# Will this change to a Trainium2 kernel pass its check?

The kernel runs 3 model parts in a row (llama1b, internvit, internlm) on the 8 cores of one Trainium2 chip. It is written with Tile and Bass and kept as a source tree under src/, which a build step joins into one file. The check builds it, runs it in the instruction-level simulator with the race detector on, and compares the outputs with a reference. The source before the change passes.

## The change

~~~diff
--- a/src/common/consts.py
+++ b/src/common/consts.py
@@ -18,7 +18,8 @@
     e.at["mask"] = pool.mark(nc.gpsimd.tensor_copy(out=a.mask[:], in_=low))
 def fixed(e):
     nc, a, dve = e.nc, e.arena, e.dve
-    for place, value in ((a.xnE[:], 0.0), (a.pick[:], 0.0), (a.kT[64:128], 0.0), (a.qT[64:128], 0.0), (a.z[:], 0.0), (a.v[:, :, :, 64:65], 1.0), (a.vecrows[:], 0.0)):
+    e.at["xnE clear"] = dve.mark(nc.vector.memset(a.xnE[:], 0.0))
+    for place, value in ((a.pick[:], 0.0), (a.kT[64:128], 0.0), (a.qT[64:128], 0.0), (a.z[:], 0.0), (a.v[:, :, :, 64:65], 1.0), (a.vecrows[:], 0.0)):
         dve.mark(nc.vector.memset(place, value))
     dve.wait(dve.last())
     e.at["fixed"] = dve.mark(nc.vector.memset(a.kT[64:65], 1.0))
--- a/src/common/exchange.py
+++ b/src/common/exchange.py
@@ -1,23 +1,23 @@
 from src.common.names import ALL
 class Exchange:
     def __init__(self, e):
-        self.e, self.first, self.sent = e, True, []
+        self.e, self.sent = e, []
     def send(self, name, out, src, tensors, after, repeat=None, rearrange=None, **sizes):
         e = self.e
         got, sent = e.gate("got_" + name, tensors[:1]), e.gate("sent_" + name, tensors[1:])
         e.pool.wait(*after, *self.sent[:-3])
-        extra = dict(bir_kernel_barrier=ALL) if self.first else {}
-        self.first = False
         kind = dict(repeat=repeat) if repeat else dict(rearrange=rearrange)
-        e.nc.gpsimd.remote_dma_broadcast_einops(out, src, remote_sem=got.sem, local_sem=sent.sem, sizes=sizes or None, **kind, **extra)
+        e.nc.gpsimd.remote_dma_broadcast_einops(out, src, remote_sem=got.sem, local_sem=sent.sem, sizes=sizes or None, **kind)
         e.at[name, "got"] = got.raise_by(16)
         e.at[name, "sent"] = sent.raise_by(e.nc.gpsimd.remote_dma_broadcast_local_sem_inc)
         self.sent.append(e.at[name, "sent"])
-    def credit(self, name, buffers, after):
+    def hello(self):
+        self.credit("hello", [], [], bir_kernel_barrier=ALL)
+    def credit(self, name, buffers, after, **how):
         e = self.e
         gate, said = e.gate("credit_" + name, []), e.gate("said_" + name, [])
         e.pool.wait(*after)
-        word = e.nc.gpsimd.remote_sem_update_broadcast(gate.sem, said.sem, replica_group_size=8, release=buffers)
+        word = e.nc.gpsimd.remote_sem_update_broadcast(gate.sem, said.sem, replica_group_size=8, release=buffers, **how)
         e.at[name] = gate.raise_by(word.ins.remote_sem_inc())
         e.at[name, "sent"] = said.raise_by(word.ins.local_sem_inc())
 
--- a/src/common/places.py
+++ b/src/common/places.py
@@ -5,7 +5,7 @@
 TOP = SLOT * SLOTS
 LATE = (TOP + 96448, TOP + 104640)
 PLAN = {
-    "hE": (SLOT * NOW, [128, 8, 768], BF),
+    "hE": (SLOT * NOW, [128, 4, 8, 256], BF),
     "ident": (TOP, [128, 128], BF),
     "mask": (TOP + 256, [128, 128], BF),
     "pick": (TOP + 512, [128, 208], BF),
@@ -39,7 +39,7 @@
     "pT": (TOP + 37408, [128, 2, 6, 4, 128], BF),
     "xE": (TOP + 49696, [128, 2048], BF),
     "xnE": (TOP + 53792, [128, 2048], BF),
-    "hsE": (TOP + 57888, [128, 48, 16], BF),
+    "hsE": (TOP + 57888, [128, 64, 16], BF),
     "part": (TOP + 49696, [128, 3, 2048], BF),
     "recvA": (TOP + 61984, [128, 3, 2048], BF),
     "recvB": (TOP + 74272, [128, 3, 2048], BF),
--- a/src/llama/attention.py
+++ b/src/llama/attention.py
@@ -2,6 +2,7 @@
 from src.common.stream import view
 from src.common.rows import BY_ROWS
 from src.llama.config import ATTENTION as C
+from src.llama.config import DIRECT
 def scores(e, t):
     softmax.scores(e, C, t, [e.at["heads", t], e.at["mask"], e.at["fixed"]])
 def maxima(e, t):
@@ -22,8 +23,8 @@
     mix.columns(e, C, t)
 def output(e, t):
     a = e.arena
-    part = a.part[:, t % 3, :]
-    mix.output(e, C, t, view(e.stream.tensor("w_o"), [2, 2048]), part, [e.stream.mark["w_o"]], [e.at[f"o{t - 3}" if t > 2 else "hE", "sent"]])
+    part, last = a.part[:, t % 3, :], [f"o{t - 3}"] if t > 2 else [f"hE{u}" for u in range(DIRECT, C.tiles)]
+    mix.output(e, C, t, view(e.stream.tensor("w_o"), [2, 2048]), part, [e.stream.mark["w_o"]], [e.at[name, "sent"] for name in last])
     if t == C.tiles - 1:
         e.stream.release("w_o", e.at["1part", t, "pe"])
     if t < 3:
--- a/src/llama/config.py
+++ b/src/llama/config.py
@@ -1,5 +1,5 @@
 from src.common.config import Attention
 TILES, WIDTH = 6, 2048
-DIRECT = 3
+DIRECT = 2
 ATTENTION = Attention("1", 4, TILES, True, 3 * ("adaa",) + 3 * ("aaaa",), q="qT", k="kT", v="v", p="pT", mix="mix", mixT="mixT", small="small", reads=512, inv=16)
 
--- a/src/llama/early.py
+++ b/src/llama/early.py
@@ -2,32 +2,34 @@
 from src.common.names import AF, CORES, OP
 from src.common.norm import inv_rms, over_rms
 from src.common.turn import columns
-from src.llama.config import DIRECT, WIDTH
-ROWS = slice(0, 48)
+from src.llama.config import DIRECT, TILES, WIDTH
+ROWS = slice(0, 16 * (TILES - DIRECT))
 def load(e):
     g, a = e.nc.gpsimd, e.arena
     gate = e.gate("early", [a.xE])
+    x = e.ins["llama1b_x"][128 * DIRECT :, :].rearrange("(s c j) f -> c s j f", c=CORES, j=16)
     for arm in g.switch_core_id(n=512):
-        first = 128 * DIRECT + 48 * (arm.logical % CORES)
-        g.dma_start(out=a.xE[ROWS, :], in_=e.ins["llama1b_x"][first : first + 48, :]).then_inc(gate.sem, 16)
+        g.dma_start(out=a.xE[ROWS, :], in_=x[arm.logical % CORES]).then_inc(gate.sem, 16)
     e.at["early"] = gate.raise_by(16)
 def norm(e, _=0):
     nc, a, act = e.nc, e.arena, e.act
     ss, rs = a.small[ROWS, 46:47], a.small[ROWS, 47:48]
-    act.wait(e.at["early"], e.at["fixed"])
+    act.wait(e.at["early"], e.at["xnE clear"])
     squared = act.mark(nc.scalar.activation(out=a.xnE[ROWS, :], in_=a.xE[ROWS, :], func=AF.Square, scale=WIDTH**-0.5, accum_out=ss))
     e.at["normedE"] = over_rms(e, a.xE, a.xnE, rs, ROWS, 0, inv_rms(e, rs, ss, squared, ROWS))
 def spread(e, _=0):
     nc, a, dve, g = e.nc, e.arena, e.dve, vectors.gain(e, "llama1b_g_a")
     dve.wait(e.at["llama1b_g_a"])
+    n = ROWS.stop
     def evacuate(b, k0, turned):
         dve.wait(turned)
         src = b.b[:].rearrange("p (k j) -> p j k", k=8)[:, ROWS, :]
-        gain = g[:, k0 : k0 + 8].unsqueeze(1).broadcast_to([128, 48, 8])
+        gain = g[:, k0 : k0 + 8].unsqueeze(1).broadcast_to([128, n, 8])
         return dve.mark(nc.vector.tensor_tensor(out=a.hsE[:, :, k0 : k0 + 8], in0=src, in1=gain, op=OP.mult))
     last = columns(e, a.xnE, slice(0, 128), 16, e.at["normedE"], evacuate)
-    e.exchange.send("hE", a.hE[:], a.hsE[:].rearrange("p j k -> p (j k)"), [a.hE, a.hsE], [last], repeat="R p f -> S p R f")
+    for s in range(TILES - DIRECT):
+        src = a.hsE[:, 16 * s : 16 * s + 16, :].rearrange("p j k -> p (j k)")
+        e.exchange.send(f"hE{DIRECT + s}", a.hE[:, s], src, [a.hE, a.hsE], [last], repeat="R p f -> S p R f")
 def turned(e, t, k):
-    first = 128 * (t - DIRECT)
-    return e.arena.hE[:].rearrange("p r (j k) -> p (r j) k", k=16)[:, first : first + 128, k]
+    return e.arena.hE[:, t - DIRECT].rearrange("p r (j k) -> p (r j) k", k=16)[:, :, k]
 
--- a/src/llama/front.py
+++ b/src/llama/front.py
@@ -34,7 +34,7 @@
 def tokens(e, t, k):
     if t < DIRECT:
         return e.arena.xT[:, t % 2, k, :], e.at["xT", t, k // 8]
-    return early.turned(e, t, k), e.at["hE", "got"]
+    return early.turned(e, t, k), e.at[f"hE{t}", "got"]
 def queries(e, t, part=slice(0, 16)):
     pe, wq = e.pe, view(e.stream.tensor("w_q"), [16, 256])
     if part.start == 0:
--- a/src/llama/middle.py
+++ b/src/llama/middle.py
@@ -3,14 +3,14 @@
 from src.common.names import AF, AXIS, OP
 from src.common.norm import EPS, inv_rms, over_rms
 from src.common.turn import scaled, turn
-from src.llama.config import WIDTH
+from src.llama.config import DIRECT, WIDTH
 def own(e, half):
     return e.arena.own1 if half else e.arena.own0
 def load(e, pid, half):
     nc, dst = e.nc, own(e, half)
     gate = e.gate(f"own{half}", [dst])
     if half:
-        e.sp.wait(e.at["qkv", 2])
+        e.sp.wait(e.at["qkv", DIRECT - 1])
     for c in range(2):
         for s in range(4):
             r, t = 64 * c + 16 * s, 3 * half + min(s, 2)
--- a/src/llama/plan.py
+++ b/src/llama/plan.py
@@ -1,5 +1,5 @@
 from src.common.stream import blocks, features, view
-FIRST = 5
+FIRST = 4
 def loads(ins):
     w = lambda name: ins["llama1b_w_" + name]
     x = lambda t: (("x", t), lambda s: [(s[:, 0:2048], ins["llama1b_x"][128 * t : 128 * t + 128, :])])
@@ -8,7 +8,6 @@
         ("w_q", lambda s: [(view(s, [16, 256])[:, 8 * i : 8 * i + 8], features(w("q")[:, :], 16)[:, 8 * i : 8 * i + 8]) for i in range(2)]),
         x(1),
         ("w_kv", lambda s: [(view(s, [16, 64], 1024 * i), features(w(c)[:, :], 16)) for i, c in enumerate("kv")]),
-        x(2),
         ("w_o", lambda s: [(view(s, [2, 2048]), blocks(w("o")[:, :]))]),
     ]
     for c, j in (("gate", 0), ("gate", 2), ("up", 0), ("up", 2), ("gate", 4), ("up", 4), ("gate", 6), ("up", 6)):
--- a/src/orders.py
+++ b/src/orders.py
@@ -1,5 +1,5 @@
 ATTENTION1 = """
-    F0 N0 w5 y0 w2 P0 f0 z0 F1 k0 R0 f1 Q1 h0 H0 F2 R1 f2 S0 h1 Q2 D0 H1 R2 M0 S1 D1 T0 t0 Q3 h2 H2 M1 V0 R3 S2 X0 h3 D2 T1 t1 Q4 M2
+    F0 N0 w5 P0 y0 f0 z0 w2 F1 k0 R0 f1 Q1 h0 H0 R1 S0 h1 Q2 D0 H1 R2 M0 S1 D1 T0 t0 Q3 h2 H2 M1 V0 R3 S2 X0 h3 D2 T1 t1 Q4 M2
     V1 H3 R4 W0 X1 T2 t2 h4 W1 V2 S3 X2 H4 D3 W2 S4 D4 q5 M3 k5 R5 T3 t3 h5 A0 H5 M4 C0 V3 E0 T4 B0 t4 X3 S5 D5 V4 W3 M5 X4 T5 t5
     W4 V5 a0 X5 c0 W5 b0 d0 p0 G1"""
 HIDDEN = "g2 g3 u2 p2 u3 p3 A1 C1 E1 g4 B1 g5 u4 p4 u5 p5 g6 g7 u6 p6 u7 p7 I0 I1 I2 I3 I4 s0 I5 s1 I6 s2 s3 I7"
--- a/src/schedule.py
+++ b/src/schedule.py
@@ -13,9 +13,10 @@
     vectors.load_gains(e, ["llama1b_g_a"], e.nc.scalar)
     rotary.load(e, 0, 3, e.nc.scalar)
     early.load(e)
-    warm.start(e, 12)
+    warm.start(e, 9)
     e.nc.scalar.preload_act_table_set(steps.EXP)
     consts.fill(e)
+    e.exchange.hello()
     consts.fixed(e)
     e.sp.wait(e.at["queued"])
     e.stream.want(*loads[1 : plan.FIRST])
@@ -29,7 +30,7 @@
     e.y = rank0.buffers(nc, BF)
     queues = {mybir.EngineType.SP, mybir.EngineType.Activation}
     with tc.manual_schedule(engines=queues):
-        with section(e, "main", ["load31", "load32", "load33", *in_flight("r0", "r2")]):
+        with section(e, "main", ["load30", "load31", "load32", *in_flight("r0", "r2")]):
             held = start(e)
             pid = nc.sync.partition_id()
             steps.run_early(e, orders.ATTENTION1 + " " + orders.HIDDEN, pid, held)
--- a/src/steps.py
+++ b/src/steps.py
@@ -37,11 +37,11 @@
 def after_early(e, step, pid, held):
     if step == "k0":
         consts.picker(e)
-    elif step == "F2":
+    elif step == "Q1":
         rotary.load(e, 3, 6, e.nc.sync)
         vectors.load_biases(e)
         vectors.load_gains(e, [n for n in vectors.GAINS if n != "llama1b_g_a"], e.nc.sync)
-        more(e, held, 1, e.at["hE", "got"])
+        more(e, held, 1, e.at["hE5", "got"])
         middle.load(e, pid, 0)
         more(e, held, 2)
     elif step == "Q2":
~~~

## Review

The diff takes the early exchange, with hE, hsE and the early rows, from three to four tiles. The name DIRECT and the keys hE, xnE, hsE, fixed and qkv stand in the diff. Which lines of src/ read or write these names, and does any old key "hE" or ("qkv", 2) remain?

~~~text
$ grep -rnE 'hE|xnE|hsE|"fixed"|"qkv"|DIRECT|exchange|FIRST|"early"|\bNOW\b|SLOTS|hello|credit' src
src/llama/config.py:3:DIRECT = 3
src/llama/tail.py:20:    e.exchange.send(f"l{i}", a.recvL[:, lo:hi, :], a.partL[:, lo:hi, :], [a.recvL, a.partL], [e.at["left", hi, q] for q in range(2)], **rows.BY_ROWS)
src/llama/tail.py:65:    e.exchange.send(f"r{lo}", a.recvR[:, lo:hi, :], part[:, s : s + hi - lo, :], [a.recvR, part], after, **rows.BY_ROWS)
src/llama/front.py:7:from src.llama.config import DIRECT, TILES, WIDTH
src/llama/front.py:26:        dve.wait(turned, e.at["llama1b_g_a"], e.at.get(("qkv", t - 2)))
src/llama/front.py:35:    if t < DIRECT:
src/llama/front.py:37:    return early.turned(e, t, k), e.at["hE", "got"]
src/llama/front.py:56:    e.at["qkv", t] = pe.mark(ins)
src/llama/front.py:58:        e.stream.release("w_q", e.at["qkv", t])
src/llama/front.py:59:        e.stream.release("w_kv", e.at["qkv", t])
src/llama/front.py:61:            e.stream.join(slot, e.at["qkv", t])
src/llama/front.py:62:    act.wait(e.at["qkv", t], e.at.get(("rs", t)), e.at.get(("turned", t - 2)))
src/llama/front.py:63:    rs = a.small[:, 8 + t : 9 + t] if t < DIRECT else 1.0
src/llama/early.py:5:from src.llama.config import DIRECT, WIDTH
src/llama/early.py:9:    gate = e.gate("early", [a.xE])
src/llama/early.py:11:        first = 128 * DIRECT + 48 * (arm.logical % CORES)
src/llama/early.py:13:    e.at["early"] = gate.raise_by(16)
src/llama/early.py:17:    act.wait(e.at["early"], e.at["fixed"])
src/llama/early.py:18:    squared = act.mark(nc.scalar.activation(out=a.xnE[ROWS, :], in_=a.xE[ROWS, :], func=AF.Square, scale=WIDTH**-0.5, accum_out=ss))
src/llama/early.py:19:    e.at["normedE"] = over_rms(e, a.xE, a.xnE, rs, ROWS, 0, inv_rms(e, rs, ss, squared, ROWS))
src/llama/early.py:27:        return dve.mark(nc.vector.tensor_tensor(out=a.hsE[:, :, k0 : k0 + 8], in0=src, in1=gain, op=OP.mult))
src/llama/early.py:28:    last = columns(e, a.xnE, slice(0, 128), 16, e.at["normedE"], evacuate)
src/llama/early.py:29:    e.exchange.send("hE", a.hE[:], a.hsE[:].rearrange("p j k -> p (j k)"), [a.hE, a.hsE], [last], repeat="R p f -> S p R f")
src/llama/early.py:31:    first = 128 * (t - DIRECT)
src/llama/early.py:32:    return e.arena.hE[:].rearrange("p r (j k) -> p (r j) k", k=16)[:, first : first + 128, k]
src/llama/plan.py:2:FIRST = 5
src/llama/attention.py:6:    softmax.scores(e, C, t, [e.at["heads", t], e.at["mask"], e.at["fixed"]])
src/llama/attention.py:26:    mix.output(e, C, t, view(e.stream.tensor("w_o"), [2, 2048]), part, [e.stream.mark["w_o"]], [e.at[f"o{t - 3}" if t > 2 else "hE", "sent"]])
src/llama/attention.py:35:    e.exchange.send(f"o{t}", dst[:, t % 3 : t % 3 + 1, :], a.part[:, t % 3 : t % 3 + 1, :], [dst, a.part], after, **BY_ROWS)
src/llama/middle.py:13:        e.sp.wait(e.at["qkv", 2])
src/llama/middle.py:60:        e.exchange.send(name, dst[:, :, 384 * c : 384 * c + 384], a.hs[:, half, ks, :].rearrange("p k n -> p (k n)"), [dst, a.hs], [last, *loaded], repeat="R p f -> S p R f")
src/internvit/down.py:18:    e.exchange.send(f"m{lo}", recv[:, at : at + hi - lo, :], a.partM[:, s : s + hi - lo, :], [recv, a.partM], after, **BY_ROWS)
src/internvit/spread.py:13:            e.exchange.send(name, dst[:, :, part], src[:, ks, :].rearrange("p k n -> p (k n)"), [dst, src], [marks[-1][1], *after], repeat="R p f -> S p R f")
src/internvit/project.py:31:    bias = vectors.bias(e, "internvit_b_" + "qkv"[i])
src/internvit/plan.py:4:    qkv = lambda s: [(view(s, [8, 384])[:, :, 128 * i : 128 * i + 128], features(w(c), 8)) for i, c in enumerate("qkv")]
src/internvit/attention.py:21:    e.exchange.send(f"o2{lo}", a.recv2[:, lo:hi, :], a.part2[:, lo:hi, :], [a.recv2, a.part2], after, **BY_ROWS)
src/schedule.py:21:    e.stream.want(*loads[1 : plan.FIRST])
src/schedule.py:22:    return loads[plan.FIRST :]
src/internlm/down.py:7:    e.exchange.send("x4", a.y4[:], src, [a.y4, a.y1], [e.at["y1", 0], e.at["hid free"]], rearrange="R i (S n) -> S (R i) n", S=8)
src/internlm/down.py:29:    e.exchange.send(f"d4{side}", recv[:], part[:].rearrange("p m n -> p (m n)"), [recv, part], marks, rearrange="R p (S f) -> S p R f", S=8)
(60 lines in all)
~~~

The grep showed 40 of 60 lines, with none from src/common, so the question of old keys stays open there. front.py:61 joins a slot on the mark ("qkv", t), on which w_q and w_kv are released too, and front.py:35-63 branches on DIRECT. Which slots are released and joined in front.py?

~~~text
$ cat -n src/llama/front.py | sed -n '1,75p'
1	from src.common import vectors
2	from src.common.stream import view
3	from src.common.names import AF
4	from src.common.norm import inv_rms
5	from src.common.turn import scaled, turn
6	from src.llama import early
7	from src.llama.config import DIRECT, TILES, WIDTH
8	def factors(e, t):
9	    nc, a, act = e.nc, e.arena, e.act
10	    x, ss = e.stream.tensor(("x", t))[:, 0:WIDTH], a.small[:, t : t + 1]
11	    act.wait(e.stream.mark["x", t])
12	    e.at["squared", t] = act.mark(nc.scalar.activation(out=a.junk[:], in_=x, func=AF.Square, scale=WIDTH**-0.5, accum_out=ss))
13	    e.at["rs", t] = inv_rms(e, a.small[:, 8 + t : 9 + t], ss, e.at["squared", t])
14	    release(e, t)
15	def release(e, t):
16	    if ("squared", t) in e.at and ("x turned", t) in e.at:
17	        e.stream.release(("x", t), e.at["x turned", t], e.at["squared", t])
18	def columns(e, t):
19	    a, pe, dve = e.arena, e.pe, e.dve
20	    x, loaded = e.stream.tensor(("x", t))[:, 0:WIDTH], e.stream.mark["x", t]
21	    block, g = x.rearrange("p (f k) -> p k f", k=16), vectors.gain(e, "llama1b_g_a")
22	    for h in range(2):
23	        b = e.banks.next(pe)
24	        pe.wait(loaded, e.at["ident"])
25	        turned = turn(e, b, [block[:, 8 * h + k, :] for k in range(8)])
26	        dve.wait(turned, e.at["llama1b_g_a"], e.at.get(("qkv", t - 2)))
27	        out, ks = a.xT[:, t % 2, 8 * h : 8 * h + 8, :], slice(8 * h, 8 * h + 8)
28	        b.free, e.at["xT", t, h] = scaled(e, out, b.b[:].rearrange("p (k n) -> p k n", n=128), g[:, ks])
29	    e.at["x turned", t] = turned
30	    release(e, t)
31	def project(e, t):
32	    queries(e, t)
33	    keys_values(e, t)
34	def tokens(e, t, k):
35	    if t < DIRECT:
36	        return e.arena.xT[:, t % 2, k, :], e.at["xT", t, k // 8]
37	    return early.turned(e, t, k), e.at["hE", "got"]
38	def queries(e, t, part=slice(0, 16)):
39	    pe, wq = e.pe, view(e.stream.tensor("w_q"), [16, 256])
40	    if part.start == 0:
41	        e.at["q", t] = e.banks.next(pe)
42	    for k in range(16)[part]:
43	        x, ready = tokens(e, t, k)
44	        pe.wait(ready, e.stream.mark["w_q", k // 8])
45	        e.nc.tensor.matmul(out=e.at["q", t].f[:, 0:256], lhsT=x, rhs=wq[:, k, :], start=k == 0, stop=k == 15)
46	def queries_first(e, t):
47	    queries(e, t, slice(0, 8))
48	def queries_last(e, t):
49	    queries(e, t, slice(8, 16))
50	def keys_values(e, t):
51	    nc, a, pe, act = e.nc, e.arena, e.pe, e.act
52	    b, wkv = e.at["q", t], view(e.stream.tensor("w_kv"), [2, 16, 64])
53	    pe.wait(e.stream.mark["w_kv"])
54	    for k in range(16):
55	        ins = nc.tensor.matmul(out=b.f[:, 256:384], lhsT=tokens(e, t, k)[0], rhs=wkv[:, :, k, :], start=k == 0, stop=k == 15)
56	    e.at["qkv", t] = pe.mark(ins)
57	    if t == TILES - 1:
58	        e.stream.release("w_q", e.at["qkv", t])
59	        e.stream.release("w_kv", e.at["qkv", t])
60	        for slot in (10, 11):
61	            e.stream.join(slot, e.at["qkv", t])
62	    act.wait(e.at["qkv", t], e.at.get(("rs", t)), e.at.get(("turned", t - 2)))
63	    rs = a.small[:, 8 + t : 9 + t] if t < DIRECT else 1.0
64	    e.at["qk", t] = act.mark(nc.scalar.activation(out=a.qk[:, t % 2], in_=b.f[:, 0:320], func=AF.Copy, scale=rs))
65	    b.free = e.at["v", t] = act.mark(nc.scalar.activation(out=a.v[:, t, 0, 0:64], in_=b.f[:, 320:384], func=AF.Copy, scale=rs))
~~~

The diff reshapes and enlarges hE and widens hsE, and the earlier grep hid src/common. Which tiles of places.py lie over the bytes of hE and of the widened hsE, and what are SLOT, NOW and SLOTS?

~~~text
$ cat -n src/common/places.py | sed -n '1,80p'
1	from math import prod
2	from src.common.names import BF, F32
3	SLOT, SLOTS = 8192, 12
4	NOW = 10
5	TOP = SLOT * SLOTS
6	LATE = (TOP + 96448, TOP + 104640)
7	PLAN = {
8	    "hE": (SLOT * NOW, [128, 8, 768], BF),
9	    "ident": (TOP, [128, 128], BF),
10	    "mask": (TOP + 256, [128, 128], BF),
11	    "pick": (TOP + 512, [128, 208], BF),
12	    "cols": (TOP + 928, [128, 8], F32),
13	    "gains": (TOP + 960, [128, 80], BF),
14	    "z": (TOP + 1312, [128, 2, 4, 65], BF),
15	    "small": (TOP + 2368, [128, 48], F32),
16	    "eps": (TOP + 2560, [128, 1], F32),
17	    "small2": (TOP + 112832, [128, 64], F32),
18	    "biased": (TOP + 113088, [128, 128], BF),
19	    "bias49": (TOP + 113344, [128, 32], BF),
20	    "half": (TOP + 113408, [128, 1], F32),
21	    "x1": (TOP + 2592, [128, 2048], F32),
22	    "own0": (TOP + 10784, [128, 2048], BF),
23	    "own1": (TOP + 86560, [128, 2048], BF),
24	    "y0": (TOP + 10784, [128, 2048], BF),
25	    "xn": (TOP + 14880, [128, 1024], BF),
26	    "junk": (TOP + 14880, [128, 2048], BF),
27	    "xn2": (TOP + 14880, [128, 1024], BF),
28	    "brow": (TOP + 16928, [33, 1024], BF),
29	    "hs": (TOP + 18976, [128, 2, 16, 48], BF),
30	    "vecrows": (TOP + 18976, [128, 128], BF),
31	    "hs2a": (TOP + 18976, [128, 8, 32], BF),
32	    "hs2b": (TOP + 19488, [128, 8, 48], BF),
33	    "hs3a": (TOP + 20256, [128, 8, 16], BF),
34	    "hs3b": (TOP + 20512, [128, 8, 64], BF),
35	    "hs4": (TOP + 21536, [128, 8, 16], BF),
36	    "blank": (TOP + 22048, [128, 512], BF),
37	    "hTA": (TOP + 22048, [128, 8, 768], BF),
38	    "silu": (TOP + 34336, [128, 2, 384], F32),
39	    "pT": (TOP + 37408, [128, 2, 6, 4, 128], BF),
40	    "xE": (TOP + 49696, [128, 2048], BF),
41	    "xnE": (TOP + 53792, [128, 2048], BF),
42	    "hsE": (TOP + 57888, [128, 48, 16], BF),
43	    "part": (TOP + 49696, [128, 3, 2048], BF),
44	    "recvA": (TOP + 61984, [128, 3, 2048], BF),
45	    "recvB": (TOP + 74272, [128, 3, 2048], BF),
46	    "xT": (TOP + 86560, [128, 2, 16, 128], BF),
47	    "qkT": (TOP + 94752, [128, 5, 768], BF),
48	    "v": (TOP + 102432, [128, 6, 1, 65], BF),
49	    "qk": (TOP + 103232, [128, 2, 5, 64], F32),
50	    "rot_a": (TOP + 105792, [128, 5, 64], F32),
51	    "rot_b": (TOP + 107072, [128, 5, 64], F32),
52	    "turned": (TOP + 108352, [128, 2, 5, 64], BF),
53	    "trig": (TOP + 109632, [128, 3, 6, 32], BF),
54	    "mix": (TOP + 110784, [128, 2, 4, 64], BF),
55	    "mixT": (TOP + 111808, [128, 2, 2, 128], BF),
56	    "hTB": (TOP + 37408, [128, 8, 768], BF),
57	    "hid": (TOP + 49696, [128, 8, 768], BF),
58	    "partL": (TOP + 61984, [128, 5, 1024], BF),
59	    "recvL": (TOP + 72224, [128, 5, 1024], BF),
60	    "recvR": (TOP + 22048, [128, 7, 1024], BF),
61	    "flat": (TOP + 91680, [128, 1024], BF),
62	    "h2Ta": (TOP + 36384, [128, 8, 256], BF),
63	    "h2Tb": (TOP + 40480, [128, 8, 384], BF),
64	    "v2": (TOP + 46624, [128, 5, 2, 65], BF),
65	    "v2T": (TOP + 47936, [128, 640], BF),
66	    "mix2": (TOP + 47936, [128, 2, 2, 64], BF),
67	    "mix2T": (TOP + 48448, [128, 2, 1, 128], BF),
68	    "q2T": (TOP + 82464, [128, 2, 640], BF),
69	    "k2T": (TOP + 85024, [128, 2, 640], BF),
70	    "p2T": (TOP + 66080, [128, 2, 5, 2, 128], BF),
71	    "part2": (TOP + 36384, [128, 5, 1024], BF),
72	    "recv2": (TOP + 72224, [128, 5, 1024], BF),
73	    "wo2": (TOP + 87584, [128, 1024], BF),
74	    "partR": (TOP + 89632, [128, 2, 1024], BF),
75	    "x1b": (TOP + 87584, [128, 1024], F32),
76	    "h3Ta": (TOP + 93728, [128, 8, 128], BF),
77	    "h3Tb": (TOP + 36384, [128, 8, 512], BF),
78	    "hid2": (TOP + 82464, [128, 4, 640], BF),
79	    "recvM": (TOP + 46624, [128, 1, 1024], BF),
80	    "partM": (TOP + 61984, [128, 5, 1024], BF),
~~~

front.py:57-61 releases w_q and w_kv and joins slots 10 and 11 on ("qkv", 5). places.py puts hE at 8192 x 10 = 81920; 4 x 8 x 256 x 2 = 16384 bytes end at TOP = 98304. hsE grows to 57888 + 2048 = 59936, inside part[2] (57888 to 61984). Open hazards: part overwrites, slot counts, barrier order, the SP wait. The diff passes a list of hE marks into mix.output: what does mix.output wait for?

~~~text
$ cat -n src/common/mix.py | sed -n '1,60p'
1	from src.common.matmul import share
2	from src.common.names import OP
3	from src.common.turn import turn
4	def values(e, c, t, ready=(), free=()):
5	    nc, a, pe, dve = e.nc, e.arena, e.pe, e.dve
6	    p, v, n = getattr(a, c.p), getattr(a, c.v), t + 1 if c.causal else c.tiles
7	    b = e.banks.next(pe)
8	    pe.wait(e.at[c.tag + "exp", t], e.at.get((c.tag + "masked", t)), *ready)
9	    for h in range(c.heads):
10	        for r in range(n):
11	            ins = nc.tensor.matmul(out=b.f[:, 65 * h : 65 * h + 65], lhsT=p[:, t % 2, r, h, :], rhs=v[:, r, h % v.shape[2], :], start=r == 0, stop=r == n - 1)
12	    e.at[c.tag + "values", t] = pe.mark(ins)
13	    o = b.f[:, 0 : 65 * c.heads].rearrange("p (h n) -> p h n", h=c.heads)
14	    at = c.inv + c.heads * (t % 2)
15	    inv = getattr(a, c.small)[:, at : at + c.heads].unsqueeze(2)
16	    dve.wait(e.at[c.tag + "values", t], e.at.get((c.tag + "mix", t - 2)))
17	    dve.wait(dve.mark(nc.vector.reciprocal(out=inv, in_=o[:, :, 64:65])), e.at.get((c.tag + "mixT", t - 2)), *free)
18	    halves, heads = (lambda x: x.rearrange("p (e j) n -> p e j n", e=2)), getattr(a, c.mix)[:, t % 2].rearrange("p (j e) n -> p e j n", e=2)
19	    b.free = e.at[c.tag + "mix", t] = dve.mark(nc.vector.tensor_tensor(out=heads, in0=halves(o[:, :, 0:64]), in1=halves(inv).broadcast_to([128, 2, c.heads // 2, 64]), op=OP.mult))
20	def columns(e, c, t):
21	    a, dve, mix, mixT = e.arena, e.dve, getattr(e.arena, c.mix), getattr(e.arena, c.mixT)
22	    b = e.banks.next(e.pe)
23	    e.pe.wait(e.at[c.tag + "mix", t])
24	    n = c.heads // 2
25	    e.at[c.tag + "mixT", t] = turn(e, b, [mix[:, t % 2, 2 * j : 2 * j + 2, :] for j in range(n)])
26	    dve.wait(e.at[c.tag + "mixT", t], e.at.get((c.tag + "part", t - 2, "pe")))
27	    b.free = e.at[c.tag + "mixed", t] = dve.mark(dve.copy(mixT[:, t % 2], b.b[:, 0 : 128 * n].rearrange("p (j n) -> p j n", j=n)))
28	def output(e, c, t, wo, part, ready=(), free=()):
29	    mixT = getattr(e.arena, c.mixT)
30	    e.pe.wait(e.at[c.tag + "mixed", t], *ready)
31	    for q, lane in enumerate(c.out_lanes[t]):
32	        cols = slice(512 * q, 512 * q + 512)
33	        pairs = [(mixT[:, t % 2, j, :], wo[:, j, cols]) for j in range(c.heads // 2)]
34	        e.at[c.tag + "part", t, "pe"], e.at[c.tag + "part", t, q] = share(e, pairs, part[:, cols], e.act if lane == "a" else e.dve, free)
~~~

The diff moves the SP work from step F2 to Q1 and rewrites ATTENTION1. Which function does each step letter run, and what does more() wait on before it loads?

~~~text
$ cat -n src/steps.py | sed -n '1,80p'
1	from src.common import consts, rank0, vectors, warm
2	from src.internlm import down as lm_down
3	from src.internlm import fold as lm_fold
4	from src.internlm import front as lm_front
5	from src.internlm import tail as lm_tail
6	from src.internlm import up as lm_up
7	from src.internvit import attention as iv_attention
8	from src.internvit import down as iv_down
9	from src.internvit import fold as iv_fold
10	from src.internvit import front as iv_front
11	from src.internvit import middle as iv_middle
12	from src.internvit import project as iv_project
13	from src.internvit import tail as iv_tail
14	from src.internvit import up as iv_up
15	from src.llama import attention, early, front, hidden, middle, rotary, tail
16	EARLY = {
17	    "N": early.norm, "P": early.spread, "F": front.columns, "f": front.factors, "Q": front.project, "q": front.queries, "y": front.queries_first, "z": front.queries_last, "k": front.keys_values, "R": rotary.products,
18	    "h": rotary.sums, "H": rotary.heads, "S": attention.scores, "D": attention.maxima, "J": attention.maxima_first, "K": attention.maxima_last,
19	    "M": attention.max_rows, "T": attention.weights, "t": attention.mask, "V": attention.values, "X": attention.columns, "W": attention.output,
20	    "A": middle.residual, "C": middle.factors, "E": middle.scale, "B": middle.spread, "G": lambda e, j: hidden.run(e, 0, j), "I": lambda e, j: hidden.run(e, 1, j),
21	    "g": lambda e, j: hidden.gate(e, 0, j), "u": lambda e, j: hidden.up(e, 0, j), "p": lambda e, j: hidden.multiply(e, 0, j), "w": warm.keep,
22	    "a": lambda e, j: hidden.part(e, 0, j, "gate", range(8)), "b": lambda e, j: hidden.part(e, 0, j, "gate", range(8, 16)),
23	    "c": lambda e, j: hidden.part(e, 0, j, "up", range(8)), "d": lambda e, j: hidden.part(e, 0, j, "up", range(8, 16)), "s": lm_fold.run,
24	}
25	LATE = {
26	    "L": tail.left, "a": tail.sum_left, "n": iv_front.norm, "p": iv_front.spread, "R": lambda e, i: (tail.right(e, 2 * i), tail.right(e, 2 * i + 1)), "r": tail.right, "c": tail.right_piece, "Y": tail.sum_right,
27	    "Q": iv_project.run, "v": iv_project.value_rows, "S": iv_attention.scores, "D": iv_attention.maxima, "M": iv_attention.max_rows,
28	    "T": iv_attention.weights, "V": iv_attention.values, "X": iv_attention.columns, "W": iv_attention.output,
29	    "e": iv_middle.early, "N": iv_middle.norm, "P": iv_middle.spread, "U": iv_up.run, "G": iv_down.run, "Z": iv_tail.run,
30	    "b": rank0.part, "w": warm.keep, "s": lm_fold.run, "y": lm_front.norm, "z": lm_front.spread, "K": lm_up.run, "J": lm_down.run, "O": lm_tail.run,
31	}
32	EXP, LN_EXP, GELU = "exp_and_others", "natural_log_exp_and_others", "gelu_apprx_tanh_and_others"
33	def more(e, held, n, *marks):
34	    e.sp.wait(*marks)
35	    e.stream.want(*held[:n])
36	    del held[:n]
37	def after_early(e, step, pid, held):
38	    if step == "k0":
39	        consts.picker(e)
40	    elif step == "F2":
41	        rotary.load(e, 3, 6, e.nc.sync)
42	        vectors.load_biases(e)
43	        vectors.load_gains(e, [n for n in vectors.GAINS if n != "llama1b_g_a"], e.nc.sync)
44	        more(e, held, 1, e.at["hE", "got"])
45	        middle.load(e, pid, 0)
46	        more(e, held, 2)
47	    elif step == "Q2":
48	        consts.bias_rows(e)
49	    elif step == "W0":
50	        vectors.turn_biases(e)
51	    elif step == "A0":
52	        more(e, held, 1, e.at["o2", "got"])
53	    elif step == "B0":
54	        more(e, held, 2, e.at["h0", "got"])
55	        middle.load(e, pid, 1)
56	    elif step == "B1":
57	        more(e, held, len(held), e.at["h1", "got"])
58	    elif step == "W5":
59	        attention.send(e, 3)
60	        e.pool.wait(e.stream.mark["w_gate", 4])
61	        attention.send(e, 4)
62	        attention.send(e, 5)
63	        more(e, held, 3, e.at["o5", "got"])
64	        through = [lane.last() for lane in (e.pe, e.act, e.dve, e.pool)]
65	        e.stream.join(12, *through)
66	        e.stream.join(13, *through)
67	    elif step == "I0":
68	        tail.clear(e)
69	        iv_fold.load(e, 0, [e.at["columns", 1]])
70	    elif step == "I3":
71	        iv_fold.run(e, 0)
72	        iv_fold.load(e, 1, [e.at["fold", 0]])
73	    elif step == "s1":
74	        iv_fold.run(e, 1)
75	    elif step == "s3":
76	        lm_fold.release(e, 0)
77	    elif step == "I7":
78	        e.at["hTB free"] = e.pe.last()
79	        e.nc.scalar.preload_act_table_set(LN_EXP)
80	SENDS = {
~~~

Still open from the diff: plan.FIRST drops to 4, one load goes, and front.py:61 calls stream.join on slots 10 and 11. How does src/common/stream.py give loads to slots, and what frees a slot?

~~~text
$ cat -n src/common/stream.py | sed -n '1,80p'
1	SHARING = 26
2	class Stream:
3	    def __init__(self, e, tensors, now):
4	        self.e, self.tensors, self.gates = e, tensors, {}
5	        self.queue, self.free, self.slot_of, self.mark, self.n = [], [(s, ()) for s in range(now)], {}, {}, 0
6	        self.touched = set()
7	    def want(self, *loads):
8	        self.queue += loads
9	        self.feed()
10	    def feed(self):
11	        e = self.e
12	        while self.queue and self.free:
13	            key, parts = self.queue.pop(0)
14	            s, marks = self.free.pop(0)
15	            self.n += 1
16	            e.sp.wait(*marks)
17	            if self.n > SHARING or s not in self.gates:
18	                self.gates[s] = e.gate(f"load{self.n:02d}", [self.tensors[s]])
19	            gate = self.gates[s]
20	            how = {} if key[0] == "x" or key in ("w_q", "w_kv", "w_o") else dict(max_dma_last_dim=2048)
21	            for i, (out, src) in enumerate(parts(self.tensors[s])):
22	                if i and key == "w_q":
23	                    gate = e.gate(f"load{self.n:02d}b", [self.tensors[s]])
24	                e.nc.sync.dma_start(out=out, in_=src, **how).then_inc(gate.sem, 16)
25	                self.mark[key] = self.mark[key, i] = gate.raise_by(16)
26	            self.slot_of[key] = s
27	            self.touched.add(s)
28	    def tensor(self, key):
29	        self.touched.add(self.slot_of[key])
30	        return self.tensors[self.slot_of[key]]
31	    def release(self, key, *marks):
32	        self.free.append((self.slot_of[key], marks))
33	        self.feed()
34	    def join(self, slot, *marks):
35	        self.free.append((slot, marks))
36	        self.feed()
37	def view(slot, shape, at=0):
38	    n = 1
39	    for s in shape:
40	        n *= s
41	    names = "abcd"[: len(shape)]
42	    return slot[:, at : at + n].rearrange(f"p ({' '.join(names)}) -> p {' '.join(names)}", **dict(zip(names, shape)))
43	def features(w, k):
44	    return w.rearrange("(p k) n -> p k n", k=k)
45	def blocks(w):
46	    return w.rearrange("(k p) n -> p k n", p=128)
~~~

steps.py shows a SP wait in more(), and stream.py reuses a slot gate up to load 26 (SHARING). mix.py:34 gives the free marks to share, imported from src/common/matmul.py; stream.py frees slots first in, first out. Where do the four hE sent marks end up, and which engine waits for them before part is written?

~~~text
$ cat -n src/common/matmul.py | sed -n '1,30p'
1	from src.common.names import AF, OP
2	HALF = 0.5
3	def chain(e, out, pairs, start=True, stop=True):
4	    last = len(pairs) - 1
5	    for i, (lhsT, rhs, *marks) in enumerate(pairs):
6	        e.pe.wait(*marks)
7	        ins = e.nc.tensor.matmul(out=out, lhsT=lhsT, rhs=rhs, start=start and i == 0, stop=stop and i == last)
8	    return e.pe.mark(ins)
9	def share(e, pairs, dst, lane, free=(), scale=None):
10	    rows = dst.shape[0]
11	    b = e.banks.next(e.pe)
12	    done = chain(e, b.f[0:rows, 0 : dst.shape[1]], pairs)
13	    lane.wait(done, *free)
14	    b.free = lane.mark(lane.copy(dst, b.f[0:rows, 0 : dst.shape[1]], scale))
15	    return done, b.free
16	def product(e, gate, up, silu, out, view, free_silu=(), free_out=()):
17	    nc, act, dve = e.nc, e.act, e.dve
18	    (bg, mg), (bu, mu) = gate, up
19	    act.wait(mg, *free_silu)
20	    m = act.mark(nc.scalar.activation(out=silu, in_=bg.f[:, 0:384], func=AF.Tanh, scale=0.5))
21	    dve.wait(m)
22	    bg.free = dve.mark(nc.vector.scalar_tensor_tensor(out=silu, in0=silu, scalar=1.0, in1=bg.f[:, 0:384], op0=OP.add, op1=OP.mult))
23	    dve.wait(mu, bg.free, *free_out)
24	    bu.free = dve.mark(nc.vector.tensor_mul(out=out, in0=view(bu.f[:, 0:384]), in1=view(silu)))
25	    return bu.free
~~~

The diff replaces the wait on "fixed" in early.norm by "xnE clear" and puts hello between fill and fixed. In consts.py, which engine writes eps, ident, vecrows and pick, and who marks them?

~~~text
$ cat -n src/common/consts.py | sed -n '1,60p'
1	from src.common.names import AXIS, OP
2	from src.common.norm import EPS
3	MASKED = -float(2**30)
4	def diagonal(nc, out, in_, pattern, fill=0.0, op=OP.is_equal, base=0):
5	    return nc.gpsimd.affine_select(out=out, in_=in_, pattern=pattern, compare_op=op, fill=fill, base=base, channel_multiplier=1)
6	def fill(e):
7	    nc, a, pool = e.nc, e.arena, e.pool
8	    one, low, dig = a.x1[:, 0:128], a.x1[:, 128:256], a.x1[:, 256:384].rearrange("p (i b) -> p i b", b=8)
9	    nc.gpsimd.memset(one, 1.0)
10	    e.at["queued"] = pool.mark(nc.gpsimd.memset(low, 0.0))
11	    pool.wait(e.at["queued"])
12	    e.at["dig"] = pool.mark(diagonal(nc, dig, one.rearrange("p (i b) -> p i b", b=8), [[-1, 16], [-16, 8]]))
13	    pool.wait(pool.mark(diagonal(nc, one, one, [[-1, 128]])))
14	    e.at["ident"] = pool.mark(nc.gpsimd.tensor_copy(out=a.ident[:], in_=one))
15	    e.at["eps"] = pool.mark(nc.gpsimd.memset(a.eps[:], EPS))
16	    e.at["half"] = pool.mark(nc.gpsimd.memset(a.half[:], -0.5))
17	    pool.wait(pool.mark(diagonal(nc, low, low, [[-1, 128]], MASKED, OP.is_ge)))
18	    e.at["mask"] = pool.mark(nc.gpsimd.tensor_copy(out=a.mask[:], in_=low))
19	def fixed(e):
20	    nc, a, dve = e.nc, e.arena, e.dve
21	    for place, value in ((a.xnE[:], 0.0), (a.pick[:], 0.0), (a.kT[64:128], 0.0), (a.qT[64:128], 0.0), (a.z[:], 0.0), (a.v[:, :, :, 64:65], 1.0), (a.vecrows[:], 0.0)):
22	        dve.mark(nc.vector.memset(place, value))
23	    dve.wait(dve.last())
24	    e.at["fixed"] = dve.mark(nc.vector.memset(a.kT[64:65], 1.0))
25	def bias_rows(e):
26	    nc, a, pool = e.nc, e.arena, e.pool
27	    one = a.x1[:, 400:432]
28	    pool.wait(pool.mark(nc.gpsimd.memset(one, 1.0)))
29	    pool.wait(pool.mark(diagonal(nc, a.bias49[:], one, [[0, 32]], base=-49)))
30	    pool.wait(pool.mark(diagonal(nc, one, one, [[0, 32]], base=-48)))
31	    groups = lambda x: x.rearrange("p (g n) -> p g n", g=4)
32	    ident, ones = groups(a.x1[:, 0:128]), one.unsqueeze(1).broadcast_to([128, 4, 32])
33	    e.at["bias rows"] = pool.mark(nc.gpsimd.tensor_tensor(out=groups(a.biased[:]), in0=ident, in1=ones, op=OP.add))
34	    pool.settle()
35	def picker(e):
36	    nc, a, dve = e.nc, e.arena, e.dve
37	    dig, ones = a.x1[:, 256:384].rearrange("p (i b) -> p i b", b=8), a.x1[:, 384:400]
38	    dve.wait(e.at["dig"])
39	    dve.wait(dve.mark(nc.vector.tensor_reduce(out=ones, in_=dig, axis=AXIS.X, op=OP.add)))
40	    e.at["pick"] = dve.mark(nc.vector.tensor_copy(out=a.pick[:, 96:112], in_=ones))
~~~

Still open: eight gates for hE instead of two and two for hello, the semaphore names, and the engine lanes that mark and wait. Where in src/common are gate, section, over_rms, inv_rms, next and load_gains defined, and which lines name vecrows and eps?

~~~text
$ grep -rnE 'def (gate|section|in_flight|over_rms|inv_rms|next|load_gains|load_biases|turn|columns|raise_by|wait|mark|last|start|keep)\b|vecrows|a\.eps|alloc_sem|semaphore|hello|bir_kernel' src/common
src/common/mix.py:20:def columns(e, c, t):
src/common/turn.py:2:def turn(e, bank, pieces, width=128):
src/common/turn.py:9:def columns(e, src, rows, blocks, ready, evacuate):
src/common/norm.py:6:    act.wait(act.mark(nc.scalar.activation(out=out, in_=x, func=AF.Ln, scale=scale, bias=e.arena.eps[rows, :])))
src/common/norm.py:8:def inv_rms(e, out, x, ready, rows=slice(0, 128), eps=EPS):
src/common/norm.py:34:def over_rms(e, x, out, rs, rw, cut, ready, free=()):
src/common/warm.py:1:def start(e, n):
src/common/warm.py:8:def keep(e, n):
src/common/sections.py:4:def section(e, name, in_flight=(), waiter=None):
src/common/banks.py:10:    def keep(self, n):
src/common/banks.py:19:    def next(self, lane):
src/common/lanes.py:4:        self.eng, self.name, self.sem, self.count, self.seen = eng, name, tc.alloc_semaphore(name), 0, {}
src/common/lanes.py:5:    def mark(self, ins):
src/common/lanes.py:9:    def last(self):
src/common/lanes.py:13:    def wait(self, *marks):
src/common/lanes.py:27:        self.name, self.sem, self.count, self.tensors = name, tc.alloc_semaphore(name), 0, tensors
src/common/lanes.py:28:    def raise_by(self, n):
src/common/consts.py:15:    e.at["eps"] = pool.mark(nc.gpsimd.memset(a.eps[:], EPS))
src/common/consts.py:21:    for place, value in ((a.xnE[:], 0.0), (a.pick[:], 0.0), (a.kT[64:128], 0.0), (a.qT[64:128], 0.0), (a.z[:], 0.0), (a.v[:, :, :, 64:65], 1.0), (a.vecrows[:], 0.0)):
src/common/vectors.py:12:def load_gains(e, names, queue):
src/common/vectors.py:23:def load_biases(e):
src/common/vectors.py:24:    rows = e.arena.vecrows
src/common/vectors.py:33:    e.dve.wait(e.pe.mark(e.nc.tensor.transpose(out=b.b[:, 0:128], in_=a.vecrows[:], identity=a.ident[:])))
src/common/env.py:19:    def gate(self, name, tensors):
src/common/places.py:30:    "vecrows": (TOP + 18976, [128, 128], BF),
src/common/exchange.py:9:        extra = dict(bir_kernel_barrier=ALL) if self.first else {}
~~~

share waits for every free mark on lane before it writes part, so the four hE sent marks guard part. In consts.py eps and ident are Pool writes, and "fixed" is DVE. hello passes bir_kernel_barrier through credit. Does remote_sem_update_broadcast in the library accept that argument and an empty release list?

~~~text
$ grep -rnE 'bir_kernel_barrier|def remote_sem_update_broadcast|remote_sem_update_broadcast\(' lib/concourse
(library or docs, not printed)
~~~

The grep showed that bass_core_rust.pyi:332-340 takes bir_kernel_barrier, so the argument is accepted; the role of an empty release was not shown. What do the stub lines from 332 say of release and of the barrier?

~~~text
$ cat -n lib/concourse/bass_core_rust.pyi | sed -n '325,400p'
(library or docs, not printed)
~~~

The stub shows that the word takes both a barrier and a release list; it does not say what an empty list does. Still open: steps.py:42 now runs load_biases at Q1, earlier than F2, and vecrows is cleared by DVE in consts.py:21. On which marks does the load of vecrows wait, and does it depend on the place in the order?

~~~text
$ cat -n src/common/vectors.py | sed -n '1,45p'
1	GAINS = {
2	    "llama1b_g_a": (0, 16), "llama1b_g_m": (16, 16), "internvit_g_a": (32, 8), "internvit_b_a": (40, 8),
3	    "internvit_g_m": (48, 8), "internvit_b_m": (56, 8), "internlm_g_m": (64, 16),
4	}
5	BIASES = {"internvit_b_up": (0, 4), "internvit_b_q": (4, 1), "internvit_b_k": (5, 1), "internvit_b_v": (6, 1)}
6	def gain(e, name):
7	    at, n = GAINS[name]
8	    return e.arena.gains[:, at : at + n]
9	def bias(e, name):
10	    at, n = BIASES[name]
11	    return e.arena.cols[:, at : at + n]
12	def load_gains(e, names, queue):
13	    for name in names:
14	        at, n = GAINS[name]
15	        out, src = e.arena.gains[:, at : at + n], e.ins[name][:]
16	        if name == "internlm_g_m":
17	            out, src = out.rearrange("p (a k) -> p a k", a=2), src.rearrange("(a p k) -> p a k", a=2, k=8)
18	        else:
19	            src = src.rearrange("(p k) -> p k", k=n)
20	        gate = e.gate(name, [e.arena.gains])
21	        queue.dma_start(out=out, in_=src).then_inc(gate.sem, 16)
22	        e.at[name] = gate.raise_by(16)
23	def load_biases(e):
24	    rows = e.arena.vecrows
25	    e.sp.wait(e.at["fixed"])
26	    gate = e.gate("biases", [rows])
27	    for name, (at, n) in BIASES.items():
28	        e.nc.sync.dma_start(out=rows[at : at + n, :], in_=e.ins[name][:].rearrange("(k p) -> k p", p=128)).then_inc(gate.sem, 16)
29	        e.at["bias_rows"] = gate.raise_by(16)
30	def turn_biases(e):
31	    a, b = e.arena, e.banks.next(e.pe)
32	    e.pe.wait(e.at["bias_rows"])
33	    e.dve.wait(e.pe.mark(e.nc.tensor.transpose(out=b.b[:, 0:128], in_=a.vecrows[:], identity=a.ident[:])))
34	    b.free = e.at["biases"] = e.dve.mark(e.nc.vector.tensor_copy(out=a.cols[:, 0:8], in_=b.b[:, 0:8]))
~~~

vectors.py:25 makes SP wait for "fixed" before vecrows is loaded, so the earlier place at Q1 stays guarded. The number of semaphores, the DMA shape in early.load and the empty release list of hello stay open. Does the changed kernel pass the check?

## Verdict

1. The change sends tiles 2 to 5 through the early exchange as four broadcasts, drops the load of x(2), and moves the kernel barrier to a hello word.
2. Memory: hE starts at 81920 and takes 16384 bytes, ending at TOP = 98304 (places.py:3-8). front.py:60-61 joins slots 10 and 11 after ("qkv", 5), the last reading. hsE ends at 57888 + 2048 = 59936, before recvA at 61984.
3. The weightiest risk is part, which lies over xE, xnE and hsE. One hE sent mark guarded it; now four do. mix.py:34 passes them to share, and matmul.py:13 makes the writing lane wait for each before the copy. Closed.
4. own1 covers xT[0], at 86560. Tiles 0 and 1 alone use xT now (front.py:35-36); the SP wait on ("qkv", 1) follows both on PE. Closed.
5. norm needs the xnE clear alone of the DVE memsets; scores still wait for "fixed", and vectors.py:25 waits for it before vecrows is loaded. Closed.
6. SP waits for hE5 at Q1, after P0 in the order; w_o follows that wait and P0 reads no w_o. Load numbers fall by one, as the section list does. A cycle is unlikely.
7. Open: the DMA of [4, 16, 2048] into 64 rows, the added semaphores, the empty release list, and whether the barrier on hello covers the later sends. Each is likely harmless, so the forecast is a pass.

Forecast: passes.

## The check

~~~text
tile_stack_llama1b_internvit_internlm.py: 52 modules, 1651 lines
Relative error of output 0 in the simulator: 4.198e-03
Relative error of output 1 in the simulator: 5.557e-03
Relative error of output 2 in the simulator: 6.660e-03
1 passed
~~~

## What the pass rests on

The check passed, which does not show why. Two candidates are the four hE sent marks before part is written (attention.py:26) and the wait on each hE got mark in front.py:37. How do the lanes in src/common/lanes.py issue waits, and do they skip a mark that the engine has already seen?

~~~text
$ cat -n src/common/lanes.py | sed -n '1,50p'
1	from src.common.names import AF, OP
2	class Lane:
3	    def __init__(self, tc, eng, name):
4	        self.eng, self.name, self.sem, self.count, self.seen = eng, name, tc.alloc_semaphore(name), 0, {}
5	    def mark(self, ins):
6	        ins.then_inc(self.sem, 1)
7	        self.count += 1
8	        return self.sem, self.count
9	    def last(self):
10	        return self.sem, self.count
11	    def settle(self):
12	        self.wait(self.last())
13	    def wait(self, *marks):
14	        for m in marks:
15	            if m is not None and self.seen.get(m[0].num, 0) < m[1]:
16	                self.eng.wait_ge(*m)
17	                self.seen[m[0].num] = m[1]
18	    def copy(self, out, in_, scale=None):
19	        act = self.name == "act"
20	        if scale is None:
21	            return (self.eng.copy if act else self.eng.tensor_copy)(out=out, in_=in_)
22	        if act:
23	            return self.eng.activation(out=out, in_=in_, func=AF.Copy, scale=scale)
24	        return self.eng.tensor_scalar(out=out, in0=in_, scalar1=scale, scalar2=None, op0=OP.mult)
25	class Gate:
26	    def __init__(self, tc, name, tensors):
27	        self.name, self.sem, self.count, self.tensors = name, tc.alloc_semaphore(name), 0, tensors
28	    def raise_by(self, n):
29	        self.count += n
30	        return self.sem, self.count
~~~

The source now holds the changed kernel. In src/orders.py, which reads of hE stand before W0, whose PE wait on w_o follows the SP wait on hE5?

~~~text
$ grep -rnE . src/orders.py
1:ATTENTION1 = """
2:    F0 N0 w5 P0 y0 f0 z0 w2 F1 k0 R0 f1 Q1 h0 H0 R1 S0 h1 Q2 D0 H1 R2 M0 S1 D1 T0 t0 Q3 h2 H2 M1 V0 R3 S2 X0 h3 D2 T1 t1 Q4 M2
3:    V1 H3 R4 W0 X1 T2 t2 h4 W1 V2 S3 X2 H4 D3 W2 S4 D4 q5 M3 k5 R5 T3 t3 h5 A0 H5 M4 C0 V3 E0 T4 B0 t4 X3 S5 D5 V4 W3 M5 X4 T5 t5
4:    W4 V5 a0 X5 c0 W5 b0 d0 p0 G1"""
5:HIDDEN = "g2 g3 u2 p2 u3 p3 A1 C1 E1 g4 B1 g5 u4 p4 u5 p5 g6 g7 u6 p6 u7 p7 I0 I1 I2 I3 I4 s0 I5 s1 I6 s2 s3 I7"
6:HAND_OVER = "L1 s4 L2 s5 L3 s6 L4 s7 L5 a0 n0 R0 p0 r2 a1 n1 r3 r4 p1 b0"
7:LAYER2 = "r5 Q0 R3 / Q1"
8:LAYER2B = """
9:    [ S0 D0 S1 v0 D1 c40 M0 c41 T0 S2 D2 M1 c42 T1 S3 D3 V0 M2 c43 T2 S4 D4 V1 X0 M3 c44 T3 V2 X1 W0 M4 V3 c45 T4 X2 W1 X3 c46 V4 W2
10:    W3 X4 c47 W4 Y0 Y1 r8 e0 N0 r9 c52 c53 P0 r12 c54 c55 ] U0 G0 b1 U1 U2 Z0 y0 U3 Y2 b2 G1 z0"""
11:LAST = "G2 G3 G4 K0 K1 K2 Z1 b3 K3 Z2 b4 J0 J1 O0 b5 O1 b6"
~~~

orders.py places W2 before q5, so at W2 the PE has no wait on hE5 got of its own; the PE wait on w_o follows the SP wait on hE5 got, a mark of arrival and not of the end of sending. Lane.wait skips marks already seen, and nothing else read so far waits for the hE5 sent mark before W2. Does the run fail without the four hE sent marks?

The output steps W0 to W2 write part over xE, xnE and hsE. hsE starts at offset 57888, where part[2] also starts (49696 + 2 x 4096), and is the source of the four hE broadcasts. The wait on the sent marks of hE2 to hE5 holds the copy of W2 until those readings end. Without it, the hE5 got mark that SP awaits before w_o says only that data arrived on this core, not that the sending to the others ended, so the race detector should report the broadcast's read against the copy.

~~~diff
--- a/src/llama/attention.py
+++ b/src/llama/attention.py
@@ -23,7 +23,7 @@
     mix.columns(e, C, t)
 def output(e, t):
     a = e.arena
-    part, last = a.part[:, t % 3, :], [f"o{t - 3}"] if t > 2 else [f"hE{u}" for u in range(DIRECT, C.tiles)]
+    part, last = a.part[:, t % 3, :], [f"o{t - 3}"] if t > 2 else []
     mix.output(e, C, t, view(e.stream.tensor("w_o"), [2, 2048]), part, [e.stream.mark["w_o"]], [e.at[name, "sent"] for name in last])
     if t == C.tiles - 1:
         e.stream.release("w_o", e.at["1part", t, "pe"])
~~~

Data race: the race detector should report RaceCondition between the copy into part[2] at W2 and the reading of hsE by an hE broadcast, likely that of hE5.

~~~text
tile_stack_llama1b_internvit_internlm.py: 52 modules, 1651 lines
E   concourse.bass_interp.WorkerRaceCondition: Worker process crashed during simulation: 1 (exit code 1), 2 (exit code 1), 3 (exit code 1), 4 (exit code 1), 5 (exit code 1), 6 (exit code 1), 7 (exit code 1), 8 (exit code 1)
E   Worker 1 raised bass_rust.RaceCondition: Single-core race (core 0)
E   WRITE(timed_kernel/part_143) without proper synchronization with prior op READ(timed_kernel/hsE_142) that updates sent_hE3 to 16, but this WRITE only waited on sent_hE3 >= 0. The prior op reads the source of core 0's remote-DMA group 2: 1 of 8 directions arrived; core 0 semaphore 119: arrival value 2, this WRITE is ordered after 16 (semaphore values counted in increments since the start of the program).
E   Prior Instruction I-1347 :  PL RemoteDMABroadcastHostgenTriggerAnt out=[dt.bfloat16@timed_kernel/hE_108_set+2048:[[8192, 128], [1, 2048]]] in=[dt.bfloat16@timed_kernel/hsE_142_set+256:[[1024, 128], [1, 256]]] contiguous_bytes=512 remote_sem=119 remote_sem_name=got_hE3 local_sem_update=SyncUpdate(sync_type='semaphore', id=120, ant_name='sent_hE3', update_mode='sem-add-imm', update_value=16, update_reg=None) src_stride_d=0 src_stride_i=262144 src_stride_j=0 dst_stride_s=512 dst_stride_i=262144 dst_stride_j=0 dim_i=128 dim_j=1 dst_shared=False cce=0 cce_dtype=0 replica_group_size=8 port_peer_only=False  layer=timed_kernel
E   Current Instruction I-1929 : ACT TensorCopy wait:S[pe]>=54 out=[dt.bfloat16@timed_kernel/part_143_set+4096:[[6144, 128], [1, 512]]] in=[dt.float32@banks_set+3072:[[4096, 128], [1, 512]]]  update:S[act]++1 layer=timed_kernel
E   Prior READ AP: PhysicalAccessPattern(ap=[[1024, 128], [1, 256]], offset=256, dtype=dt.bfloat16, dynamic_ap_info=None, memref='timed_kernel/hsE_142', memsetref='timed_kernel/hsE_142_set', shape_register=None, bass_ap=None)
E   Current WRITE AP: PhysicalAccessPattern(ap=[[6144, 128], [1, 512]], offset=4096, dtype=dt.bfloat16, dynamic_ap_info=None, memref='timed_kernel/part_143', memsetref='timed_kernel/part_143_set', shape_register=None, bass_ap=None)
E   Shadow view of prior READ:150
E   Shadow view of current WRITE:595
E   Prior Instruction Traceback:
E     File "test_sim_stack_llama1b_internvit_internlm.py", line 1161, in test_tile_stack_llama1b_internvit_internlm
E       _rtest()
E     File "test_sim_stack_llama1b_internvit_internlm.py", line 867, in test_tile_stack_llama1b_internvit_internlm
E       _ret = tile_stack_llama1b_internvit_internlm_kernel(tc, ins, outs)
E     File "src/main.py:6, in tile_stack_llama1b_internvit_internlm_kernel
E       schedule__run(tc, ins, outs)
E     File "src/schedule.py:36, in schedule__run
E       steps__run_early(e, orders__ATTENTION1 + " " + orders__HIDDEN, pid, held)
E     File "src/steps.py:108, in steps__run_early
E       steps__EARLY[step[0]](e, int(step[1]))
E     File "src/llama/early.py:32, in llama_early__spread
E       e.exchange.send(f"hE{llama_config__DIRECT + s}", a.hE[:, s], src, [a.hE, a.hsE], [last], repeat="R p f -> S p R f")
E     File "src/common/exchange.py:10, in send
E       e.nc.gpsimd.remote_dma_broadcast_einops(out, src, remote_sem=got.sem, local_sem=sent.sem, sizes=sizes or None, **kind)
E     File "concourse/bass.py", line 830, in remote_dma_broadcast_einops
E   Current Instruction Traceback:
E     File "test_sim_stack_llama1b_internvit_internlm.py", line 1161, in test_tile_stack_llama1b_internvit_internlm
E       _rtest()
E     File "test_sim_stack_llama1b_internvit_internlm.py", line 867, in test_tile_stack_llama1b_internvit_internlm
E       _ret = tile_stack_llama1b_internvit_internlm_kernel(tc, ins, outs)
E     File "src/main.py:6, in tile_stack_llama1b_internvit_internlm_kernel
E       schedule__run(tc, ins, outs)
E     File "src/schedule.py:36, in schedule__run
E       steps__run_early(e, orders__ATTENTION1 + " " + orders__HIDDEN, pid, held)
E     File "src/steps.py:108, in steps__run_early
E       steps__EARLY[step[0]](e, int(step[1]))
E     File "src/llama/attention.py:27, in llama_attention__output
E       common_mix__output(e, llama_config__ATTENTION, t, common_stream__view(e.stream.tensor("w_o"), [2, 2048]), part, [e.stream.mark["w_o"]], [e.at[name, "sent"] for name in last])
E     File "src/common/mix.py:34, in common_mix__output
...
E     File "src/common/lanes.py:21, in copy
E       return (self.eng.copy if act else self.eng.tensor_copy)(out=out, in_=in_)
E   caused by RuntimeError: in instruction I-1929: OpDebugInfo(OpDebugInfoData { op_name: None, tensorizer_id: None, filename: Some("tile_stack_llama1b_internvit_internlm.py"), lineno: Some(208), bass_funcname: Some("common_lanes__Lane.copy"), kernel_name: Some("test_tile_stack_llama1b_internvit_internlm:timed_kernel"), 
E   (The other workers' errors are in this exception's `raised`, and on stderr.)
1 failed
~~~

## Why

In src/common/places.py, part[2] and hsE both begin at TOP + 57888, and hsE is the source of the four hE broadcasts. For tiles 0 to 2, src/llama/attention.py passes the sent marks of hE2 to hE5 through mix.output to share, whose lane waits for them before it copies into part. With those marks removed, the race detector reported RaceCondition: an ACT copy into part[2] against the reading of hsE by the hE3 broadcast. That run removed all four marks together, so it does not isolate each one, and no run isolates the other parts of the change.

In these runs, the copies into part, which lies over the source hsE, held where the writing lanes waited for every sent mark of the broadcasts from hsE, and one of them raced where those waits were missing.

Read before the verdict: src/llama/front.py:1-75, src/common/places.py:1-80, src/common/mix.py:1-60, src/steps.py:1-80, src/common/stream.py:1-80, src/common/matmul.py:1-30, src/common/consts.py:1-60, lib/concourse/bass_core_rust.pyi:325-400, src/common/vectors.py:1-45.
